# Will this change to a Trainium2 kernel pass its check?

The kernel runs 3 model parts in a row (starcoder3, gmlpb, pe) on the 8 cores of one Trainium2 chip. It is written with Tile and Bass and kept as a source tree under src/, which a build step joins into one file. The check builds it, runs it in the instruction-level simulator with the race detector on, and compares the outputs with a reference. The source before the change passes.

## The change

~~~diff
--- a/src/common/arena.py
+++ b/src/common/arena.py
@@ -7,7 +7,7 @@
     "turned": (2, 3),
     "mixed": 4,
     "beside": (5, 6, 7),
-    "first_norm": (0, 1, 2, 3),
+    "first_norm": (0, 1, 2, 3, 4),
     "queries": (0, 1, 2, 3, 4, 5),
     "rotation": (6, 7),
     "turn_a": (1, 2, 3),
--- a/src/common/attention.py
+++ b/src/common/attention.py
@@ -8,6 +8,7 @@
     def __init__(self, k, scores, weights, turned, banks, small):
         self.k, self.scores, self.weights, self.turned, self.banks, self.small = k, scores, weights, turned, banks, small
         self.count, self.out_credit, self.last = 0, {}, {}
+        self.outs = set()
     def begin(self, tile):
         k, width, keys = self.k, 128 * tile.n, tile.keys()
         scores = k.bank(self.scores.take(k.PE))[:, 0:width]
@@ -47,6 +48,7 @@
     def product(self, tile):
         k, pT = self.k, self.pT(tile)
         k.PE.wait(tile.ready, self.out_credit.get(tile.bank))
+        self.outs.add(tile.bank)
         for j in range(tile.n):
             last = k.pe.matmul(tile.out(), tile.value(j), pT[:, j, :], start=j == 0, stop=j == tile.n - 1)
         tile.done = k.PE.mark(last)
--- a/src/common/flip.py
+++ b/src/common/flip.py
@@ -13,10 +13,10 @@
     if on_act:
         return k.ACT.mark(k.act.activation(out, in_, ACT.Identity, bias=bias, scale=gain))
     return k.DVE.mark(k.dve.tensor_scalar(out, in_, gain, bias, OP.mult, OP.add))
-def turn_rows(k, own, n, blocks, ready, gain, bias, banks, on_act=False):
-    rows, bank = n.shape[0], banks.take(k.PE)
+def turn_rows(k, own, block, blocks, ready, gain, bias, banks, on_act=False):
+    rows, bank = own.shape[-1], banks.take(k.PE)
     k.PE.wait(ready)
-    view, turned = flip(k, bank, [n[:, b, :] for b in blocks], k.mem["ident"][:], rows)
+    view, turned = flip(k, bank, [block(b) for b in blocks], k.mem["ident"][:], rows)
     (k.ACT if on_act else k.DVE).wait(turned)
     for i, b in enumerate(blocks):
         point = affine_copy(k, on_act, own[:, i, :], view[:, i, :], gain(b), bias(b))
--- a/src/common/norm_rows.py
+++ b/src/common/norm_rows.py
@@ -1,11 +1,13 @@
 from src.common.kern import OP
 EPS = 1e-5
-def row_stats(k, x, stats, mv, ready=None, eps=EPS):
-    dve, (rows, width) = k.DVE, x.shape
-    n = width // 512
-    for i in range(n):
+def row_stats(k, pieces, stats, mv, ready=None, eps=EPS):
+    dve, n = k.DVE, len(pieces)
+    for i, piece in enumerate(pieces):
+        x = piece()
+        rows = x.shape[0]
         dve.wait(ready[i] if ready else None)
-        dve.mark(k.dve.bn_stats(stats[:rows, i, :], x[:, 512 * i : 512 * i + 512]))
+        last = k.dve.bn_stats(stats[:rows, i, :], x)
+    dve.mark(last)
     dve.wait_own()
     dve.mark(k.dve.bn_aggr(mv[:rows, :], stats[:rows, 0:n, :]))
     dve.wait_own()
@@ -14,14 +16,8 @@
     rows, cols = variance.shape
     k.POOL.wait(k.DVE.mark(k.dve.tensor_scalar(variance, variance, eps, None, OP.add)))
     return k.POOL.mark(k.pool.tensor_tensor(variance, variance, k.mem["minus_half"][:rows, :cols], OP.pow))
-def center_scale(k, out, x, mv, ready, pieces=1):
+def center_scale(k, out, x, mv, ready=None):
     k.DVE.wait(ready)
-    rows, width = x.shape
-    n = width // pieces
-    points = []
-    for i in range(pieces):
-        cols = slice(n * i, n * i + n)
-        args = mv[:rows, 0:1], mv[:rows, 1:2], OP.subtract, OP.mult
-        points.append(k.DVE.mark(k.dve.tensor_scalar(out[:, cols], x[:, cols], *args)))
-    return points
+    rows = x.shape[0]
+    return k.DVE.mark(k.dve.tensor_scalar(out, x, mv[:rows, 0:1], mv[:rows, 1:2], OP.subtract, OP.mult))
 
--- a/src/common/rows.py
+++ b/src/common/rows.py
@@ -1,10 +1,7 @@
 from concourse import bass
 P, OWN = 128, 16
-def own_rows(k, out, dram, tiles):
-    pairs = []
-    for n, t in enumerate(tiles):
-        pairs.append((out[OWN * n : OWN * n + OWN, :], dram[bass.ds(k.pid * OWN + P * t, OWN), :]))
-    return pairs
+def own_rows(k, dram, cols):
+    return dram.rearrange("(t q) f -> t q f", q=P)[:, bass.ds(k.pid * OWN, OWN), cols]
 def natural(by_core, first, n):
     cols = by_core[:, :, OWN * first : OWN * (first + n)]
     return cols.rearrange("q c (t p) -> q t c p", p=OWN)
--- a/src/common/setup.py
+++ b/src/common/setup.py
@@ -12,7 +12,8 @@
         at(f"vec{page}", [128, 128], F32, offset + 512 * page, ("start", "end"))
     at("small", [128, 64], F32, offset + 1024, ("start", "end"))
     at("minus_half", [128, 8], F32, offset + 1280, ("start", "end"))
-    return offset + 1312
+    at("scratch", [128, 8], F32, offset + 1312, ("start", "end"))
+    return offset + 1344
 def matrices(k):
     m = k.mem
     with section(k, "identity"):
@@ -37,6 +38,9 @@
         cols = k.vec.columns(name)
         point = k.ACT.mark(k.act.mul(cols, cols, factor))
     k.over(point, bank, f"vec{page}")
+def table(k, function):
+    with section(k, f"table_{function}"):
+        k.ACT.mark(k.act.activation(k.mem["scratch"][:, 0:1], k.mem["minus_half"][:, 0:1], function))
 def warm(k, n, name, bank=7):
     with section(k, f"warm_{name}"):
         for i in range(n):
--- a/src/common/weave.py
+++ b/src/common/weave.py
@@ -29,7 +29,6 @@
             next(it)
         att.over()
         banks.over(k)
-        for bank, point in att.out_credit.items():
-            k.over(point, bank)
-        k.over([(line, line.count, k.section_id) for line in (k.PE, k.ACT) if line.count], mix)
+        ends = [(line, line.count, k.section_id) for line in (k.PE, k.ACT) if line.count]
+        k.over(ends, mix, *(bank for bank in att.outs if bank in k.touched))
 
--- a/src/gmlpb/rows.py
+++ b/src/gmlpb/rows.py
@@ -7,15 +7,15 @@
 def stats(k, b, x):
     with section(k, f"gm_rowstats{b}"):
         small = k.mem["small"]
-        row_stats(k, x(), small[0:ROWS, 0:6].rearrange("p (n s) -> p n s", s=6), small[0:ROWS, 48:50])
+        row_stats(k, [x], small[0:ROWS, 0:6].rearrange("p (n s) -> p n s", s=6), small[0:ROWS, 48:50])
 def turn(k, b, x):
     m = k.mem
     with section(k, f"gm_turn{b}"):
         turns = Ring([0])
-        (ready,) = center_scale(k, m["gm_rows_n"][:], x(), m["small"][0:ROWS, 48:50], None)
+        ready = center_scale(k, m["gm_rows_n"][:], x(), m["small"][0:ROWS, 48:50])
         gain, bias = (lambda i: k.vec(f"gm_g_a{b}", i)), (lambda i: k.vec(f"gm_b_a{b}", i))
-        n = m["gm_rows_n"][:].rearrange("r (k p) -> r k p", p=128)
-        k.over(turn_rows(k, m["gm_h_own"], n, range(KT), ready, gain, bias, turns), "gm_h_own")
+        block = lambda i: m["gm_rows_n"][:, 128 * i : 128 * i + 128]
+        k.over(turn_rows(k, m["gm_h_own"], block, range(KT), ready, gain, bias, turns), "gm_h_own")
         turns.over(k)
 def add_bias(k, b, x):
     with section(k, f"gm_bias{b}"):
--- a/src/pe/enter.py
+++ b/src/pe/enter.py
@@ -6,17 +6,17 @@
     with section(k, "pe_stats"):
         small = k.mem["small"]
         stats_ = small[:, 0:6].rearrange("p (n s) -> p n s", s=6)
-        row_stats(k, k.mem["gm_y"][0:ROWS, :], stats_, small[:, 48:50])
+        row_stats(k, [lambda: k.mem["gm_y"][0:ROWS, :]], stats_, small[:, 48:50])
 def norm(k):
     m = k.mem
     with section(k, "pe_in"):
-        (ready,) = center_scale(k, m["pe_n"][:], m["gm_y"][0:ROWS, :], m["small"][:, 48:50], None)
+        ready = center_scale(k, m["pe_n"][:], m["gm_y"][0:ROWS, :], m["small"][:, 48:50])
         points, gain, bias = [], (lambda i: k.vec("pe_g_a", i)), (lambda i: k.vec("pe_b_a", i))
-        n, banks = m["pe_n"][:].rearrange("r (k p) -> r k p", p=P), Ring([0, 1])
+        block, banks = (lambda i: m["pe_n"][:, P * i : P * i + P]), Ring([0, 1])
         for half in range(2):
             own = m["pe_h_own"][:, 4 * half : 4 * half + 4, :]
             shifted = [(lambda i, f=f: f(4 * half + i)) for f in (gain, bias)]
-            points.append(turn_rows(k, own, n, range(4), ready, *shifted, banks, on_act=half == 1))
+            points.append(turn_rows(k, own, block, range(4), ready, *shifted, banks, on_act=half == 1))
         banks.over(k)
         k.over(points, "pe_h_own")
 def tables(k):
--- a/src/pe/layer.py
+++ b/src/pe/layer.py
@@ -1,15 +1,17 @@
 from src.common.exchange import meeting
+from src.common.kern import ACT
 from src.common.order import Ring, section
 from src.common.parts import Parts
 from src.common.root import LastOutput, Output
+from src.common.setup import table
 from src.gmlpb import rows
 from src.pe import attend, enter, loads, mlp, owned, qkv
 from src.pe.config import COLS, TILES
 def early_loads(k):
     k.stream.send([loads.tables(k), loads.w_qkv(k), loads.weights(k, "o")])
 def late_loads(k):
+    k.stream.send([loads.repeated(k, "pe_scales", ("ls_a", "ls_m")), loads.repeated(k, "pe_bias", ("b_o", "b_down"))])
     k.stream.send([loads.weights(k, "up"), loads.weights(k, "down")])
-    k.stream.send([loads.repeated(k, "pe_scales", ("ls_a", "ls_m")), loads.repeated(k, "pe_bias", ("b_o", "b_down"))])
 def send_parts(k, meet):
     for t in range(TILES):
         meet.scatter_rows(k.mem[f"pe_recv{t}"][:], k.mem[f"pe_part{t}"][:])
@@ -30,6 +32,7 @@
     k.rest.fill("pe_h")
     late_loads(k)
     qkv.run(k)
+    table(k, ACT.Exp)
     k.rest.fill("pe_qkv")
     recv = [m[f"pe_recv{t}"][:] for t in range(TILES)]
     high = [k.rest.output(range(2)), k.rest.output(range(2, 5))]
@@ -46,6 +49,7 @@
             owned.norm(k, ready, turns)
             sums.over(k)
             turns.over(k)
+        table(k, ACT.Gelu_apprx_tanh)
         meet.gather_turned(m["pe_h2"][:], m["pe_h2_own"])
         owned.base(k, 1, lambda cols: m["pe_x4"][:, cols])
         k.rest.fill("pe_h2")
--- a/src/pe/owned.py
+++ b/src/pe/owned.py
@@ -26,13 +26,15 @@
 def norm(k, ready, turns):
     m, small = k.mem, k.mem["small"]
     mv, last = small[:, 50:52], {}
-    rstd = row_stats(k, m["pe_x4"][:], small[:, 12:24].rearrange("p (n s) -> p n s", s=6), mv, ready)
-    scaled = center_scale(k, m["pe_n2"][:], m["pe_x4"][:], mv, rstd, pieces=2)
+    half = [lambda name, i=i: m[name][:, 512 * i : 512 * i + 512] for i in range(2)]
+    pieces = [lambda i=i: half[i]("pe_x4") for i in range(2)]
+    rstd = row_stats(k, pieces, small[:, 12:24].rearrange("p (n s) -> p n s", s=6), mv, ready)
+    scaled = [center_scale(k, half[i]("pe_n2"), half[i]("pe_x4"), mv, rstd) for i in range(2)]
     gain, bias = (lambda b: k.vec("pe_g_m", b)), (lambda b: k.vec("pe_b_m", b))
     for g in range(2):
         own, blocks = m["pe_h2_own"][:, 4 * g : 4 * g + 4, :], range(4 * g, 4 * g + 4)
-        n = m["pe_n2"][:].rearrange("r (k p) -> r k p", p=128)
-        point = turn_rows(k, own, n, blocks, scaled[g], gain, bias, turns, on_act=g == 1)
+        block = lambda b: m["pe_n2"][:, 128 * b : 128 * b + 128]
+        point = turn_rows(k, own, block, blocks, scaled[g], gain, bias, turns, on_act=g == 1)
         last[point[0]] = point
     k.over(list(last.values()), "pe_h2_own")
     assert KT == 8
--- a/src/starcoder3/config.py
+++ b/src/starcoder3/config.py
@@ -5,7 +5,10 @@
 KT = WIDTH // P
 TILES, WINDOW_TILES = 5, 4
 UP_BLOCKS = HIDDEN // CORES // P
-GROUPS = (5, 5, 7, 7)
+PIECE = 6
+PIECES = KT // PIECE
+GROUPS = (5, 5, 5, 5, 4)
+LAST = len(GROUPS) - 1
 HALF = KT // 2
 COLS = WIDTH // 512
 ROWS = 16 * TILES
@@ -18,6 +21,10 @@
         self.at = slice(first, first + n)
 A, B = Chunk("A", 0, 2), Chunk("B", 2, 3)
 CHUNKS = (A, B)
+def piece(rows, g):
+    return rows[:, P * PIECE * g : P * PIECE * (g + 1)]
+def block(rows, b):
+    return piece(rows, b // PIECE).rearrange("r (p j) -> r j p", j=PIECE)[:, b % PIECE, :]
 def group_of(groups):
     return [(g, i) for g, n in enumerate(groups) for i in range(n)]
 
--- a/src/starcoder3/layer.py
+++ b/src/starcoder3/layer.py
@@ -2,7 +2,8 @@
 from src.common.exchange import meeting
 from src.common.order import Ring, section
 from src.common.parts import Parts
-from src.common.setup import warm
+from src.common.kern import ACT
+from src.common.setup import table, warm
 from src.gmlpb import layer as gm_layer
 from src.gmlpb import loads as gm_loads
 from src.gmlpb import positions as gm_positions
@@ -10,9 +11,9 @@
 from src.gmlpb.config import OWN as GM_OWN
 from src.pe import loads as pe_loads
 from src.starcoder3 import attend, down, kv, ln1, loads, q, residual, up
-from src.starcoder3.config import A, B, COLS, TILES, UP_BLOCKS
+from src.starcoder3.config import A, B, COLS, LAST, TILES, UP_BLOCKS
 def first_loads(k):
-    k.stream.send([loads.rows(k)])
+    k.stream.send(loads.rows(k))
     k.side_stream.send([loads.affine(k), loads.vectors(k), loads.rotation(k), loads.bias_kv(k)])
     k.stream.send([load for g in range(4) for load in loads.w_kv(k, g)])
     k.stream.send([loads.w_q(k, g) for g in range(4)], max_dma_last_dim=768)
@@ -22,8 +23,9 @@
     k.stream.send([(name, dmas)] + gm_loads.biases(k))
 def queries(k):
     m = k.mem
-    with meeting(k, [m[f"sc_h{g}"][:] for g in range(4)] + [m["sc_k_raw"][:], m["sc_v"][:]]) as meet:
-        warm(k, 34, "start")
+    with meeting(k, [m[f"sc_h{g}"][:] for g in range(LAST + 1)] + [m["sc_k_raw"][:], m["sc_v"][:]]) as meet:
+        table(k, ACT.Exp)
+        warm(k, 28, "start")
         ln1.affine(k)
         ln1.run(k)
         ln1.send(k, meet)
@@ -31,13 +33,14 @@
         kv.send(k, meet)
         ln1.vectors(k)
         ln1.tables(k)
-    k.stream.hold(["sc_h3"])
+    k.stream.hold([f"sc_h{LAST}"])
     k.stream.send(loads.residual(k))
-    k.stream.send([loads.w_o(k, h) for h in range(3)] + [loads.w_up(k, g) for g in range(4)])
+    k.stream.send([loads.w_o(k, h) for h in range(3)] + [loads.w_up(k, g) for g in range(3)])
     other_vectors(k)
     for c in (A, B):
         residual.add_bias(k, c, "b_o")
     q.run(k)
+    k.stream.send([loads.w_up(k, 3)])
 def attention(k):
     m, woven = k.mem, attend.Woven(k)
     outs = [m[f"sc_recv{t}"][:] for t in range(TILES)] + [m[f"sc_h2{c.name}{half}"][:] for c in (A, B) for half in range(2)]
@@ -80,6 +83,7 @@
     for b in range(2):
         gm_positions.permute(k, b)
 def sum_b(k):
+    table(k, ACT.Gelu_apprx_tanh)
     with section(k, "sc_sumB"):
         sums = Ring(BANKS["sums_b"])
         for j in range(COLS):
--- a/src/starcoder3/ln1.py
+++ b/src/starcoder3/ln1.py
@@ -1,33 +1,41 @@
 from src.common.arena import BANKS
-from src.common.flip import turn_rows
+from src.common.flip import flip, turn_rows
 from src.common.norm_rows import center_scale, row_stats
 from src.common.order import Ring, section
 from src.common.setup import turn_vectors
-from src.starcoder3.config import GROUPS, KT, P, SCALE, TILES, TOKENS
+from src.starcoder3.config import GROUPS, P, PIECE, PIECES, SCALE, TILES, TOKENS, block, piece
 def run(k):
     m = k.mem
     with section(k, "sc_stats"):
         small = m["small"]
         stats, mv = small[:, 0:36].rearrange("p (n s) -> p n s", s=6), small[:, 48:50]
-        row_stats(k, m["sc_x"][:], stats, mv)
+        row_stats(k, [lambda i=i: m[f"sc_x_{i // 3}"][:, 512 * (i % 3) : 512 * (i % 3) + 512] for i in range(6)], stats, mv)
     with section(k, "sc_ln1"):
-        n, banks, first = m["sc_n"], Ring(BANKS["first_norm"]), 0
-        scaled = center_scale(k, n[:], m["sc_x"][:], m["small"][:, 48:50], None, pieces=2)
+        n, banks, first, scaled = m["sc_n"], Ring(BANKS["first_norm"]), 0, []
+        gain, bias = (lambda b: k.affine("g_a", b)), (lambda b: k.affine("b_a", b))
         for g, blocks in enumerate(GROUPS):
-            gain, bias = (lambda b: k.affine("g_a", b)), (lambda b: k.affine("b_a", b))
-            own, view = m[f"sc_h_own{g}"], n[:].rearrange("r (p k) -> r k p", k=KT)
-            point = turn_rows(k, own, view, range(first, first + blocks), scaled, gain, bias, banks, on_act=g in (1, 3))
+            tiles = range(first, first + blocks)
+            while len(scaled) < min(PIECES, -(-tiles.stop // PIECE) + (g == 0)):
+                i = len(scaled)
+                x = piece(m[f"sc_x_{i // 2}"][:], i % 2)
+                scaled.append(center_scale(k, piece(n[:], i), x, m["small"][:, 48:50]))
+            own, ready = m[f"sc_h_own{g}"], scaled[(tiles.stop - 1) // PIECE]
+            point = turn_rows(k, own, lambda b: block(n[:], b), tiles, ready, gain, bias, banks, on_act=g in (1, 3))
             k.over(point, f"sc_h_own{g}")
             first += blocks
         banks.over(k)
 def affine(k):
     with section(k, "sc_affine"):
-        k.POOL.mark(k.pool.tensor_copy(k.mem["sc_affine"][:], k.mem["sc_affine_raw"][:]))
+        raw = k.mem["sc_affine_raw"][:].rearrange("r (p j) -> r j p", j=PIECE)
+        view, turned = flip(k, 5, [raw[:, j, :] for j in range(PIECE)], k.mem["ident"][:], 4 * PIECES)
+        out = k.mem["sc_affine"][:].rearrange("p i (g j) -> p i g j", j=PIECE)
+        k.ACT.wait(turned)
+        k.ACT.mark(k.act.copy(out, view.rearrange("p j (i g) -> p i g j", g=PIECES)))
 def vectors(k):
     with section(k, "sc_vectors"):
         turn_vectors(k, 0, 4, scaled=[("sc_b_q", SCALE)])
 def send(k, meet):
-    for g in range(4):
+    for g in range(len(GROUPS)):
         meet.gather_turned(k.mem[f"sc_h{g}"][:], k.mem[f"sc_h_own{g}"])
 def tables(k):
     m = k.mem
--- a/src/starcoder3/loads.py
+++ b/src/starcoder3/loads.py
@@ -1,18 +1,20 @@
 from src.common.rows import own_rows
-from src.starcoder3.config import A, B, P, TILES
-def tiles(dram):
-    return dram.rearrange("(p k) f -> p k f", p=P)
+from src.starcoder3.config import A, B, P, PIECE, PIECES, TILES, WIDTH
+def piece(dram, g):
+    return dram[P * PIECE * g : P * PIECE * (g + 1), :].rearrange("(p j) f -> p j f", p=P)
 def whole(k, name, source):
     return name, [(k.mem[name][:], source)]
 def rows(k):
-    return "sc_x", own_rows(k, k.mem["sc_x"], k.ins["starcoder3_x"], range(TILES))
+    half, x = WIDTH // 2, k.ins["starcoder3_x"]
+    return [(f"sc_x_{i}", [(k.mem[f"sc_x_{i}"][:], own_rows(k, x, slice(half * i, half * i + half)))]) for i in range(2)]
 def vectors(k):
     names = ("b_q", "b_up")
     return k.vec.loads(0, [("sc_" + name, "starcoder3_" + name) for name in names])
 def affine(k):
     out, pairs = k.mem["sc_affine_raw"], []
     for i, name in enumerate(("g_a", "b_a", "g_m", "b_m")):
-        pairs.append((out[:, i, :], k.ins["starcoder3_" + name].rearrange("(p k) -> p k", p=P)))
+        row = k.ins["starcoder3_" + name].rearrange("(g c) -> g c", g=PIECES)
+        pairs.append((out[PIECES * i : PIECES * (i + 1), :], row))
     return "sc_affine_raw", pairs
 def rotation(k):
     out = k.mem["sc_rot_raw"]
@@ -21,19 +23,20 @@
     out = k.mem["sc_bias_kv"]
     return "sc_bias_kv", [(out[:, 256 * i : 256 * i + 256], k.ins["starcoder3_" + n][:].unsqueeze(0)) for i, n in enumerate(("b_k", "b_v"))]
 def w_kv(k, g):
-    return [whole(k, f"sc_w{n}{g}", tiles(k.ins["starcoder3_w_" + n])[:, 6 * g : 6 * g + 6, :]) for n in "kv"]
+    return [whole(k, f"sc_w{n}{g}", piece(k.ins["starcoder3_w_" + n], g)) for n in "kv"]
 def w_q(k, g):
-    return whole(k, f"sc_wq{g}", tiles(k.ins["starcoder3_w_q"])[:, 6 * g : 6 * g + 6, :])
+    return whole(k, f"sc_wq{g}", piece(k.ins["starcoder3_w_q"], g))
 def w_up(k, g):
-    return whole(k, f"sc_wup{g}", tiles(k.ins["starcoder3_w_up"])[:, 6 * g : 6 * g + 6, :])
+    return whole(k, f"sc_wup{g}", piece(k.ins["starcoder3_w_up"], g))
 def w_o(k, h):
     return whole(k, f"sc_wo{h}", k.ins["starcoder3_w_o"][P * h : P * h + P, :])
 def w_down(k, b):
     return whole(k, f"sc_wdown{b}", k.ins["starcoder3_w_down"][P * b : P * b + P, :])
 def residual(k):
-    x, out = k.mem["sc_x"], []
+    out, half = [], WIDTH // 2
     for c in (A, B):
-        name, rows_ = f"sc_x1{c.name}", x[16 * c.first : 16 * c.first + c.rows, :]
-        out.append((name, [(k.mem[name][:], rows_)], "sc_x"))
+        name, rows_ = f"sc_x1{c.name}", slice(16 * c.first, 16 * c.first + c.rows)
+        pairs = [(k.mem[name][:, half * i : half * i + half], k.mem[f"sc_x_{i}"][rows_, :]) for i in range(2)]
+        out.append((name, pairs, "sc_x_0", "sc_x_1"))
     return out
 
--- a/src/starcoder3/plan.py
+++ b/src/starcoder3/plan.py
@@ -1,5 +1,5 @@
 from src.common.kern import BF16, F32
-from src.starcoder3.config import A, B, CHUNKS, COLS, GROUPS, HALF, HEADS, KT, ROWS, TILES, TOKENS, UP_BLOCKS, WIDTH
+from src.starcoder3.config import A, B, CHUNKS, COLS, GROUPS, HALF, HEADS, KT, P, PIECE, PIECES, ROWS, TILES, TOKENS, UP_BLOCKS, WIDTH
 SLOT = 6144
 RA, RB, RC, RD, RE, RF, S = 0, 31232, 61952, 92672, 129536, 147968, 166400
 def place(k, s):
@@ -31,7 +31,7 @@
         at(f"sc_high_recv{t}", [128, 512 * (COLS - 1)], BF16, RD + 5120 * t, ("gm_0", "end"))
     at("sc_affine", [128, 4, KT], F32, places["end"] + 2560, ("start", "sc_upA"))
     at("vec_rows1", [128, 128], BF16, places["end"] + 2944, ("start", "sc_upA"))
-    at("sc_affine_raw", [128, 4, KT], BF16, RC + 4 * SLOT + 1280, ("start", "sc_ln1"))
+    at("sc_affine_raw", [4 * PIECES, P * PIECE], BF16, RC + 4 * SLOT + 1280, ("start", "sc_ln1"))
     at("sc_y0", [ROWS, 512], BF16, places["end"], ("gm_0", "end"))
     return places
 def weights(at):
@@ -39,20 +39,21 @@
         at(f"sc_wk{g}", [128, 6, 256], BF16, RB + SLOT * g, ("start", "sc_kv"))
         at(f"sc_wv{g}", [128, 6, 256], BF16, RB + SLOT * g + 3072, ("start", "sc_kv"))
         at(f"sc_wq{g}", [128, 6, 384], BF16, RE + 4608 * g, ("start", "sc_q"))
-        at(f"sc_wup{g}", [128, 6, 768], BF16, RD + 9216 * g, ("start", "sc_upB"))
+        at(f"sc_wup{g}", [128, 6, 768], BF16, RD + 9216 * g, ("sc_att" if g == 3 else "start", "sc_upB"))
     for h in range(HEADS):
         at(f"sc_wo{h}", [128, WIDTH], BF16, RF + SLOT * h, ("start", "sc_collectA"))
     for b in range(UP_BLOCKS):
         base, first = (RE, "sc_att") if b < 3 else (RF, "sc_upA")
         at(f"sc_wdown{b}", [128, WIDTH], BF16, base + SLOT * (b % 3), (first, "gm_1"))
 def first_norm(at):
-    at("sc_x", [ROWS, WIDTH], BF16, RC, ("start", "sc_ln1"))
+    at("sc_x_0", [ROWS, WIDTH // 2], BF16, RC, ("start", "sc_ln1"))
+    at("sc_x_1", [ROWS, WIDTH // 2], BF16, RB + 4 * SLOT, ("start", "sc_ln1"))
     at("sc_n", [ROWS, WIDTH], BF16, RC + SLOT, ("start", "sc_ln1"))
-    own, all_ = RC + 2 * SLOT, RA
+    own, slots = RC + 2 * SLOT, (RA, RA + 6400, RA + 12800, RA + 22016, RD + 27648)
     for g, n in enumerate(GROUPS):
         at(f"sc_h_own{g}", [128, n, ROWS], BF16, own, ("start", "sc_kv"))
-        at(f"sc_h{g}", [128, 8, n, ROWS], BF16, all_ + 256 * (g == 3), ("start", "sc_q"))
-        own, all_ = own + 160 * n, all_ + 1280 * n
+        at(f"sc_h{g}", [128, 8, n, ROWS], BF16, slots[g], ("start", "sc_q"))
+        own += 160 * n
     at("sc_k_rows", [ROWS, 256], BF16, RC + 2 * SLOT + 3840, ("start", "sc_kv"))
     at("sc_k_dup", [128, 8, ROWS], BF16, RC + 2 * SLOT + 4352, ("start", "sc_kv"))
     at("sc_v_dup", [ROWS, 8, 128], BF16, RC + 3 * SLOT, ("start", "sc_kv"))
--- a/src/starcoder3/q.py
+++ b/src/starcoder3/q.py
@@ -2,7 +2,7 @@
 from src.common.order import Ring, section
 from src.common.rope import Rotation
 from src.common.rows import by_tile, natural
-from src.starcoder3.config import CHUNKS, GROUPS, HEADS, KT, P, SCALE
+from src.starcoder3.config import CHUNKS, GROUPS, HEADS, KT, LAST, P, SCALE
 def group(k, pair, g):
     m, (head, c, bank) = k.mem, pair
     out, first = by_tile(k.bank(bank)[:, 0 : c.size]), sum(GROUPS[:g])
@@ -16,7 +16,7 @@
     m = k.mem
     with section(k, "sc_q"):
         pairs = [(head, c, BANKS["queries"][2 * head + i]) for head in range(HEADS) for i, c in enumerate(CHUNKS)]
-        for g in range(3):
+        for g in range(LAST):
             for pair in pairs:
                 group(k, pair, g)
         raws, banks = Ring([f"sc_raw{i}" for i in range(3)]), Ring(BANKS["rotation"])
@@ -28,7 +28,7 @@
         for pair in pairs + [None]:
             if pair:
                 head, c, bank = pair
-                ready, psum = group(k, pair, 3), k.bank(bank)[:, 0 : c.size]
+                ready, psum = group(k, pair, LAST), k.bank(bank)[:, 0 : c.size]
             if begun:
                 (h, b), (raw, at, point) = begun
                 raws.at = at
--- a/src/starcoder3/residual.py
+++ b/src/starcoder3/residual.py
@@ -3,7 +3,7 @@
 from src.common.kern import OP
 from src.common.norm_rows import center_scale, inverse_root
 from src.common.order import Ring, section
-from src.starcoder3.config import HALF, KT, WIDTH
+from src.starcoder3.config import HALF, PIECE, WIDTH, block, piece
 def add_bias(k, chunk, name):
     x1, row = k.mem[f"sc_x1{chunk.name}"], k.ins["starcoder3_" + name][:].unsqueeze(0)
     k.pool.dma_start(out=x1[:], in_=row.to_broadcast([chunk.rows, WIDTH]), accum_op=OP.add, max_dma_last_dim=3072)
@@ -21,22 +21,21 @@
         k.DVE.mark(k.dve.bn_aggr(mv[:rows, :], k.mem["small"][:rows, 16:52].rearrange("p (n s) -> p n s", s=6)))
         k.DVE.wait_own()
         inverse_root(k, mv[:rows, 1:2])
-def scale(k, chunk):
+def scale(k, chunk, half):
     x1, n, mv = k.mem[f"sc_x1{chunk.name}"], k.mem[f"sc_n2{chunk.name}"], k.mem["small"][:, 52:54]
-    return center_scale(k, n[:], x1[:], mv, None, pieces=3)
+    return [center_scale(k, piece(n[:], g), piece(x1[:], g), mv) for g in (2 * half, 2 * half + 1)]
 def turn(k, chunk, half, ready, banks):
     own, n, points = k.mem[f"sc_h2{chunk.name}_own{half}"], k.mem[f"sc_n2{chunk.name}"], []
     gain, bias = (lambda b: k.affine("g_m", b)), (lambda b: k.affine("b_m", b))
     for i in range(2):
-        blocks = range(HALF * half + 6 * i, HALF * half + 6 * i + 6)
-        piece, view = own[:, 6 * i : 6 * i + 6, :], n[:].rearrange("r (p k) -> r k p", k=KT)
-        points.append(turn_rows(k, piece, view, blocks, ready, gain, bias, banks, i == 1))
+        blocks, out = range(HALF * half + PIECE * i, HALF * half + PIECE * (i + 1)), own[:, PIECE * i : PIECE * (i + 1), :]
+        points.append(turn_rows(k, out, lambda b: block(n[:], b), blocks, ready[i], gain, bias, banks, on_act=i == 0))
     k.over(points, f"sc_h2{chunk.name}_own{half}")
 def turn_and_send(k, chunk, meet, free, pieces=lambda half: None):
     name, banks = chunk.name, Ring(free)
     for half in range(2):
         with section(k, f"sc_turn{name}{half}"):
-            scaled = scale(k, chunk) if half == 0 else None
+            scaled = scale(k, chunk, half)
             pieces(half)
             turn(k, chunk, half, scaled, banks)
             banks.over(k)
~~~

## Review

The diff moves the load of sc_wup3 behind q.run, places sc_h4 at RD + 27648 where sc_wup3 (RD + 9216 * 3) also lies, and splits sc_x. In which order does src/starcoder3/layer.py issue stream loads, holds and sections around queries and attention?

~~~text
$ cat -n src/starcoder3/layer.py | sed -n '1,75p'
1	from src.common.arena import BANKS
2	from src.common.exchange import meeting
3	from src.common.order import Ring, section
4	from src.common.parts import Parts
5	from src.common.setup import warm
6	from src.gmlpb import layer as gm_layer
7	from src.gmlpb import loads as gm_loads
8	from src.gmlpb import positions as gm_positions
9	from src.gmlpb.config import BLOCKS as GM_BLOCKS
10	from src.gmlpb.config import OWN as GM_OWN
11	from src.pe import loads as pe_loads
12	from src.starcoder3 import attend, down, kv, ln1, loads, q, residual, up
13	from src.starcoder3.config import A, B, COLS, TILES, UP_BLOCKS
14	def first_loads(k):
15	    k.stream.send([loads.rows(k)])
16	    k.side_stream.send([loads.affine(k), loads.vectors(k), loads.rotation(k), loads.bias_kv(k)])
17	    k.stream.send([load for g in range(4) for load in loads.w_kv(k, g)])
18	    k.stream.send([loads.w_q(k, g) for g in range(4)], max_dma_last_dim=768)
19	def other_vectors(k):
20	    name, dmas = k.vec.loads(1, gm_loads.vectors(k) + pe_loads.vectors(k))
21	    dmas += k.vec.own_loads(1, gm_loads.own_vectors(k), GM_BLOCKS, GM_OWN)
22	    k.stream.send([(name, dmas)] + gm_loads.biases(k))
23	def queries(k):
24	    m = k.mem
25	    with meeting(k, [m[f"sc_h{g}"][:] for g in range(4)] + [m["sc_k_raw"][:], m["sc_v"][:]]) as meet:
26	        warm(k, 34, "start")
27	        ln1.affine(k)
28	        ln1.run(k)
29	        ln1.send(k, meet)
30	        kv.run(k)
31	        kv.send(k, meet)
32	        ln1.vectors(k)
33	        ln1.tables(k)
34	    k.stream.hold(["sc_h3"])
35	    k.stream.send(loads.residual(k))
36	    k.stream.send([loads.w_o(k, h) for h in range(3)] + [loads.w_up(k, g) for g in range(4)])
37	    other_vectors(k)
38	    for c in (A, B):
39	        residual.add_bias(k, c, "b_o")
40	    q.run(k)
41	def attention(k):
42	    m, woven = k.mem, attend.Woven(k)
43	    outs = [m[f"sc_recv{t}"][:] for t in range(TILES)] + [m[f"sc_h2{c.name}{half}"][:] for c in (A, B) for half in range(2)]
44	    with meeting(k, outs) as meet:
45	        woven.run("sc_att0", 11)
46	        attend.send(k, meet, [0, 1])
47	        def sum_piece(mixed, j):
48	            residual.collect_piece(k, A, j, woven.banks)
49	        woven.run("sc_att1", 2)
50	        woven.extra = [lambda mixed, j=j: sum_piece(mixed, j) for j in range(COLS)]
51	        woven.parts.evacuate_by(("act",))
52	        woven.run("sc_att2", 1)
53	        attend.send(k, meet, [2])
54	        k.stream.hold(["sc_recv2"])
55	        k.stream.send([loads.w_down(k, b) for b in range(3)])
56	        woven.run("sc_att3", 2)
57	        residual.norm(k, A)
58	        woven.run("sc_att4", 1)
59	        parts = Parts(k, Ring(BANKS["rest"]), ("act",))
60	        def last_pieces(half):
61	            attend.project(k, parts, TILES - 1, half)
62	            parts.banks.over(k)
63	        residual.turn_and_send(k, A, meet, BANKS["turn_a"], last_pieces)
64	        with section(k, "sc_att5"):
65	            for j in range(2, COLS):
66	                attend.project(k, parts, TILES - 1, j)
67	            parts.banks.over(k)
68	        attend.send(k, meet, range(3, TILES))
69	        residual.add_bias(k, A, "b_down")
70	        gm_layer.vectors(k)
71	        up.blocks(k, A, 0)
72	        sum_b(k)
73	        up.blocks(k, A, 1, range(3))
74	        residual.turn_and_send(k, B, meet, BANKS["turn_b"])
75	        up.blocks(k, A, 1, range(3, UP_BLOCKS))
~~~

src/starcoder3/layer.py lines 34 to 40 hold the stream on sc_h3 and send residual, w_o and w_up before q.run; the change sends sc_wup3 after it. What does the stream behind these send and hold names wait for? A likely home is src/common/stream.py.

~~~text
$ cat -n src/common/stream.py | sed -n '1,60p'
1	class Stream:
2	    def __init__(self, k, name, engine, depth):
3	        self.k, self.name, self.engine, self.turn = k, name, engine, 0
4	        self.held = k.tc.alloc_semaphore(f"{name}_held")
5	        self.ring = [k.tc.alloc_semaphore(f"{name}{i}") for i in range(depth)]
6	    def hold(self, names):
7	        done = {}
8	        with self.k.tc.tile_critical(name=f"{self.name}_hold{self.turn}", done=done):
9	            tensors = [self.k.mem[x][:] for x in names]
10	            self.engine.keepalive_nop([self.engine.lower_ap(x) for x in tensors])
11	            self.engine.nop().then_inc(self.held, 1)
12	            done[(self.held, 1)] = tensors
13	    def send(self, loads, **how):
14	        assert len(loads) <= len(self.ring)
15	        done = {}
16	        with self.k.tc.tile_critical(name=f"{self.name}_{self.turn}", done=done):
17	            for name, dmas, *sources in loads:
18	                sem = self.ring[self.turn % len(self.ring)]
19	                self.turn += 1
20	                for out, in_ in dmas:
21	                    self.engine.dma_start(out=out, in_=in_, **how).then_inc(sem, 16)
22	                done[(sem, 16 * len(dmas))] = [self.k.mem[x][:] for x in (name, *sources)]
~~~

src/starcoder3/layer.py lines 35 to 40 put add_bias and q.run after the loads, and the diff gives sc_x_1 and sc_h4 new places and sc_wup3 a later start of its lifetime. Where does src/starcoder3/plan.py place every neighbour of RD, RB + 4 * SLOT and RA, and between which sections?

~~~text
$ cat -n src/starcoder3/plan.py | sed -n '1,80p'
1	from src.common.kern import BF16, F32
2	from src.starcoder3.config import A, B, CHUNKS, COLS, GROUPS, HALF, HEADS, KT, ROWS, TILES, TOKENS, UP_BLOCKS, WIDTH
3	SLOT = 6144
4	RA, RB, RC, RD, RE, RF, S = 0, 31232, 61952, 92672, 129536, 147968, 166400
5	def place(k, s):
6	    at = k.mem.place
7	    weights(at)
8	    first_norm(at)
9	    for i, c in enumerate(CHUNKS):
10	        at(f"sc_x1{c.name}", [c.rows, WIDTH], BF16, s + 6144 * i, ("start", "end"))
11	    s += 12288
12	    at("sc_bias_kv", [1, 512], BF16, s, ("start", "sc_kv"))
13	    places = {"bias0": s, "att": s + 4096, "mix": s + 16640, "h2own": s + 20480, "end": s + 24320}
14	    attention(at, places)
15	    for h in range(2):
16	        at(f"sc_h2A_own{h}", [128, HALF, A.rows], BF16, places["bias0"] + 2048 + 768 * h, ("sc_collectA", "sc_upA"))
17	        own = places["end"] + 3200 if h else places["h2own"] + 2560
18	        at(f"sc_h2B_own{h}", [128, HALF, B.rows], BF16, own, ("sc_collectA", "sc_upA"))
19	        at(f"sc_h2A{h}", [128, 8, HALF, A.rows], BF16, RA + 6400 * h, ("sc_collectA", "sc_upA"))
20	        at(f"sc_h2B{h}", [128, 8, HALF, B.rows], BF16, RA + 12800 + 9216 * h, ("sc_collectA", "sc_upB"))
21	    at("sc_hidA", [128, UP_BLOCKS, 256], BF16, places["att"], ("sc_upA", "gm_1"))
22	    at("sc_hidB", [128, UP_BLOCKS, 384], BF16, places["att"] + 3072, ("sc_upA", "pe_in"))
23	    at("sc_n2A", [A.rows, WIDTH], BF16, RB, ("sc_collectA", "sc_collectA"))
24	    at("sc_n2B", [48, WIDTH], BF16, RB + SLOT, ("sc_collectA", "sc_upA"))
25	    for t in range(TILES):
26	        at(f"sc_part{t}", [128, WIDTH], BF16, RB + SLOT * t, ("sc_att", "sc_att" if t < 2 else "sc_collectA"))
27	        at(f"sc_recv{t}", [128, WIDTH], BF16, RC + SLOT * t, ("sc_att", "sc_collectA"))
28	        at(f"sc_low_part{t}", [128, 512], BF16, RB + SLOT * t, ("sc_upB", "gm_0"))
29	        at(f"sc_low_recv{t}", [128, 512], BF16, RC + SLOT * t, ("sc_upA", "gm_0"))
30	        at(f"sc_high_part{t}", [128, 512 * (COLS - 1)], BF16, RB + SLOT * t + 1024, ("gm_0", "pe_in"))
31	        at(f"sc_high_recv{t}", [128, 512 * (COLS - 1)], BF16, RD + 5120 * t, ("gm_0", "end"))
32	    at("sc_affine", [128, 4, KT], F32, places["end"] + 2560, ("start", "sc_upA"))
33	    at("vec_rows1", [128, 128], BF16, places["end"] + 2944, ("start", "sc_upA"))
34	    at("sc_affine_raw", [128, 4, KT], BF16, RC + 4 * SLOT + 1280, ("start", "sc_ln1"))
35	    at("sc_y0", [ROWS, 512], BF16, places["end"], ("gm_0", "end"))
36	    return places
37	def weights(at):
38	    for g in range(4):
39	        at(f"sc_wk{g}", [128, 6, 256], BF16, RB + SLOT * g, ("start", "sc_kv"))
40	        at(f"sc_wv{g}", [128, 6, 256], BF16, RB + SLOT * g + 3072, ("start", "sc_kv"))
41	        at(f"sc_wq{g}", [128, 6, 384], BF16, RE + 4608 * g, ("start", "sc_q"))
42	        at(f"sc_wup{g}", [128, 6, 768], BF16, RD + 9216 * g, ("start", "sc_upB"))
43	    for h in range(HEADS):
44	        at(f"sc_wo{h}", [128, WIDTH], BF16, RF + SLOT * h, ("start", "sc_collectA"))
45	    for b in range(UP_BLOCKS):
46	        base, first = (RE, "sc_att") if b < 3 else (RF, "sc_upA")
47	        at(f"sc_wdown{b}", [128, WIDTH], BF16, base + SLOT * (b % 3), (first, "gm_1"))
48	def first_norm(at):
49	    at("sc_x", [ROWS, WIDTH], BF16, RC, ("start", "sc_ln1"))
50	    at("sc_n", [ROWS, WIDTH], BF16, RC + SLOT, ("start", "sc_ln1"))
51	    own, all_ = RC + 2 * SLOT, RA
52	    for g, n in enumerate(GROUPS):
53	        at(f"sc_h_own{g}", [128, n, ROWS], BF16, own, ("start", "sc_kv"))
54	        at(f"sc_h{g}", [128, 8, n, ROWS], BF16, all_ + 256 * (g == 3), ("start", "sc_q"))
55	        own, all_ = own + 160 * n, all_ + 1280 * n
56	    at("sc_k_rows", [ROWS, 256], BF16, RC + 2 * SLOT + 3840, ("start", "sc_kv"))
57	    at("sc_k_dup", [128, 8, ROWS], BF16, RC + 2 * SLOT + 4352, ("start", "sc_kv"))
58	    at("sc_v_dup", [ROWS, 8, 128], BF16, RC + 3 * SLOT, ("start", "sc_kv"))
59	    at("sc_rot_raw", [128, 2, TILES, 64], BF16, RC + 3 * SLOT + 2048, ("start", "sc_ln1"))
60	    at("vec_rows0", [128, 128], BF16, RC + 3 * SLOT + 4608, ("start", "sc_q"))
61	    at("sc_k_raw", [128, 8, ROWS], BF16, RC + 4 * SLOT, ("start", "sc_q"))
62	def attention(at, places):
63	    s = places["att"]
64	    at("sc_q", [128, HEADS, TOKENS], BF16, s, ("sc_q", "sc_att"))
65	    at("sc_kT", [128, TOKENS], BF16, s + 3840, ("sc_q", "sc_att"))
66	    at("sc_v", [128, TILES, 128], BF16, s + 5120, ("sc_kv", "sc_att"))
67	    for i in range(3):
68	        at(f"sc_p{i}", [128, 512], BF16, s + 6400 + 1024 * i, ("sc_att", "sc_att"))
69	        at(f"sc_pT{i}", [128, 512], BF16, s + 9472 + 1024 * i, ("sc_att", "sc_att"))
70	        at(f"sc_raw{i}", [128, 384], BF16, s + 6400 + 768 * i, ("sc_q", "sc_q"))
71	    for i in range(4):
72	        at(f"sc_turn{i}", [128, 384], BF16, s + 8704 + 768 * i, ("sc_q", "sc_q"))
73	    at("sc_mix", [128, HEADS, TOKENS], BF16, places["mix"], ("sc_att", "sc_collectA"))
74	    at("sc_cos", [128, TOKENS], BF16, places["h2own"], ("start", "sc_q"))
75	    at("sc_sin", [128, TOKENS], BF16, places["h2own"] + 1280, ("start", "sc_q"))
~~~

src/common/stream.py lines 17 to 22 end each load on a ring semaphore listed in done, and the diff places sc_h4 at RD + 27648 on bytes of sc_wup3, kept apart by lifetime. Which files define section, over, touched, bank, mark, wait_own and place, and which code uses out_credit?

~~~text
$ grep -rnE 'def (section|over|bank|mark|wait|wait_own|place|flip|take|keys|begin|gather_turned|__getitem__|warm)\b|touched|out_credit|\.outs\b|Stream\(|class ' src
src/starcoder3/config.py:12:class Chunk:
src/starcoder3/plan.py:5:def place(k, s):
src/starcoder3/rest.py:8:class Rest:
src/starcoder3/rest.py:52:        out = k.outs[0][128 * tiles.start : 128 * tiles.stop, 512:]
src/starcoder3/attend.py:26:class Woven:
src/pe/layer.py:18:    y1 = Output(k, "y1", lambda t: m["gm_y"][16 * t : 16 * t + 16, :], 512, k.outs[1][:, :], range(4))
src/pe/layer.py:20:    y2 = LastOutput(k, halves, lambda t, cols: m[f"pe_y{cols.start // 512}"][16 * t : 16 * t + 16, :], k.outs[2], range(TILES))
src/pe/plan.py:4:def place(k, places):
src/schedule.py:15:    k.stream, k.side_stream = Stream(k, "sp", k.sp, 12), Stream(k, "act", k.act, 5)
src/common/flip.py:2:def flip(k, bank, blocks, ident, width):
src/common/parts.py:1:class Parts:
src/common/kern.py:9:class Kern:
src/common/kern.py:11:        self.tc, self.nc, self.ins, self.outs = tc, tc.nc, ins, outs
src/common/kern.py:15:        self.section_id, self.touched, self.listed = 0, None, None
src/common/kern.py:22:        if self.touched is not None:
src/common/kern.py:23:            self.touched[name] = tensor
src/common/kern.py:24:    def over(self, points, *names):
src/common/kern.py:32:    def bank(self, i):
src/common/arena.py:20:class Placed:
src/common/arena.py:23:    def __getitem__(self, key):
src/common/arena.py:26:class Arena:
src/common/arena.py:32:    def place(self, name, shape, dtype, offset, life):
src/common/arena.py:41:    def __getitem__(self, name):
src/common/stream.py:1:class Stream:
src/common/order.py:2:class Line:
src/common/order.py:6:    def mark(self, instruction):
src/common/order.py:10:    def wait(self, *points):
src/common/order.py:16:    def wait_own(self):
src/common/order.py:18:class Ring:
src/common/order.py:21:    def take(self, writer):
src/common/order.py:28:    def over(self, k):
src/common/order.py:33:def section(k, name):
src/common/order.py:37:    k.touched, k.listed, done = {}, {}, {}
src/common/order.py:40:        for name, tensor in k.touched.items():
src/common/order.py:47:    k.touched = k.listed = None
src/common/setup.py:6:def place(k, offset):
src/common/setup.py:40:def warm(k, n, name, bank=7):
src/common/weave.py:23:                mixed[u] = att.out_credit[before.bank] = k.ACT.mark(k.act.copy(out, psum))
src/common/weave.py:32:        for bank, point in att.out_credit.items():
src/common/root.py:2:class Output:
(56 lines in all)
~~~

The grep placed section, Ring and Line in src/common/order.py, over and bank in src/common/kern.py, Placed in src/common/arena.py, and the sp stream depth of 12 in src/schedule.py line 15. What does a section hand to later users for each touched tile, and what do mark, wait and wait_own count?

~~~text
$ cat -n src/common/order.py | sed -n '1,60p'
1	from contextlib import contextmanager
2	class Line:
3	    def __init__(self, k, engine, name):
4	        self.k, self.engine, self.count = k, engine, 0
5	        self.sem = k.tc.alloc_semaphore(name)
6	    def mark(self, instruction):
7	        instruction.then_inc(self.sem, 1)
8	        self.count += 1
9	        return self, self.count, self.k.section_id
10	    def wait(self, *points):
11	        for point in points:
12	            if isinstance(point, list):
13	                self.wait(*point)
14	            elif point and point[2] == self.k.section_id:
15	                self.engine.wait_ge(point[0].sem, point[1])
16	    def wait_own(self):
17	        self.engine.wait_ge(self.sem, self.count)
18	class Ring:
19	    def __init__(self, buffers):
20	        self.buffers, self.credit, self.turn, self.at = list(buffers), [None] * len(buffers), 0, 0
21	    def take(self, writer):
22	        self.at = self.turn % len(self.buffers)
23	        self.turn += 1
24	        writer.wait(self.credit[self.at])
25	        return self.buffers[self.at]
26	    def free(self, points, at=None):
27	        self.credit[self.at if at is None else at] = points
28	    def over(self, k):
29	        for name, points in zip(self.buffers, self.credit):
30	            if points:
31	                k.over(points, name)
32	@contextmanager
33	def section(k, name):
34	    k.section_id += 1
35	    for line in k.lines:
36	        line.count = 0
37	    k.touched, k.listed, done = {}, {}, {}
38	    with k.tc.tile_critical(name=name, done=done):
39	        yield
40	        for name, tensor in k.touched.items():
41	            points = k.listed.get(name) or [(line, line.count) for line in k.lines if line.count]
42	            for point in points:
43	                done.setdefault((point[0].sem, point[1]), []).append(tensor[:])
44	        for line in k.lines:
45	            if line.count:
46	                done.setdefault((line.sem, line.count), [])
47	    k.touched = k.listed = None
~~~

src/common/order.py, printed above, reads k.touched and k.listed; the diff passes bank 5 to flip in affine and takes the tiles there through k.mem. What do Kern.over and Kern.bank in src/common/kern.py record in touched and listed, and which bank dtype do they give?

~~~text
$ cat -n src/common/kern.py | sed -n '1,60p'
1	from concourse import mybir
2	from src.common.arena import Arena
3	from src.common.order import Line
4	BF16, F32 = mybir.dt.bfloat16, mybir.dt.float32
5	OP, ACT = mybir.AluOpType, mybir.ActivationFunctionType
6	AX = mybir.AxisListType
7	CORES = 8
8	EVERYONE = [list(range(CORES))]
9	class Kern:
10	    def __init__(self, tc, ins, outs):
11	        self.tc, self.nc, self.ins, self.outs = tc, tc.nc, ins, outs
12	        nc = tc.nc
13	        self.pe, self.act, self.dve, self.pool, self.sp = nc.tensor, nc.scalar, nc.vector, nc.gpsimd, nc.sync
14	        self.pid = nc.sync.partition_id()
15	        self.section_id, self.touched, self.listed = 0, None, None
16	        self.mem = Arena(nc, self.touch)
17	        self.banks = [nc.alloc_psum_tensor(f"bank{i}", [128, 512], F32) for i in range(8)]
18	        engines = (("pe", nc.tensor), ("act", nc.scalar), ("dve", nc.vector), ("pool", nc.gpsimd))
19	        self.lines = [Line(self, engine, name + "_line") for name, engine in engines]
20	        self.PE, self.ACT, self.DVE, self.POOL = self.lines
21	    def touch(self, name, tensor):
22	        if self.touched is not None:
23	            self.touched[name] = tensor
24	    def over(self, points, *names):
25	        points = points if isinstance(points, list) else [points]
26	        if all(point[2] == self.section_id for point in points):
27	            for name in names:
28	                self.listed[name] = points
29	    def affine(self, name, tile):
30	        i = ("g_a", "b_a", "g_m", "b_m").index(name)
31	        return self.mem["sc_affine"][:, i, tile : tile + 1]
32	    def bank(self, i):
33	        self.touch(i, self.banks[i])
34	        return self.banks[i][:]
35	    def bank16(self, i):
36	        return self.bank(i).bitcast(BF16)
~~~

The grep found Arena.place at line 32 and Arena.__getitem__ at line 41 of src/common/arena.py; place takes the new ranges of sc_h4 and sc_x_1 and the new lifetime of sc_wup3. Does the arena check lifetimes of an older tile and a newer one at the same bytes?

~~~text
$ cat -n src/common/arena.py | sed -n '1,80p'
1	import math
2	from concourse import mybir
3	from src.stages import WHEN
4	SLAB = 207 * 1024
5	BANKS = {
6	    "scores": (0, 1),
7	    "turned": (2, 3),
8	    "mixed": 4,
9	    "beside": (5, 6, 7),
10	    "first_norm": (0, 1, 2, 3),
11	    "queries": (0, 1, 2, 3, 4, 5),
12	    "rotation": (6, 7),
13	    "turn_a": (1, 2, 3),
14	    "hidden": (0, 1, 2, 3, 4, 5),
15	    "sums_b": (6, 7),
16	    "turn_b": (0, 1, 6, 7),
17	    "low": (4, 5, 6),
18	    "rest": (6, 7),
19	}
20	class Placed:
21	    def __init__(self, name, handle, touch):
22	        self.name, self.handle, self.touch, self.shape = name, handle, touch, handle.shape
23	    def __getitem__(self, key):
24	        self.touch(self.name, self.handle)
25	        return self.handle[key]
26	class Arena:
27	    def __init__(self, nc, touch):
28	        self.nc, self.touch = nc, touch
29	        self.base = -(-nc.sbuf_base // 32) * 32
30	        nc.alloc_sbuf_tensor("arena", [128, SLAB], mybir.dt.uint8)
31	        self.placed, self.tensors = [], {}
32	    def place(self, name, shape, dtype, offset, life):
33	        size, life = math.prod(shape[1:]) * mybir.dt.size(dtype), (WHEN[life[0]], WHEN[life[1]])
34	        assert offset % 32 == 0 and offset + size <= SLAB, (name, offset, size)
35	        for other, at, length, lives in self.placed:
36	            apart = at + length <= offset or offset + size <= at or lives[1] < life[0] or life[1] < lives[0]
37	            assert apart, f"{name} {offset, size, life} meets {other} {at, length, lives}"
38	        self.placed.append((name, offset, size, life))
39	        handle = self.nc.alloc_sbuf_tensor_at(name, list(shape), dtype, offset=self.base + offset)
40	        self.tensors[name] = Placed(name, handle, self.touch)
41	    def __getitem__(self, name):
42	        return self.tensors[name]
~~~

Sections name touched tiles in done, with over shortening the point; Arena lines 32 to 38 assert lifetimes. Open hazards: sc_wup3 overwriting sc_h4 early, ring semaphore reuse after shifted turns, a fifth gather, bank 5 and 4 sharing, scratch moving offsets, unmarked bn_stats, DMA shape of own_rows. In src/starcoder3/q.py, which point releases sc_h4?

~~~text
$ cat -n src/starcoder3/q.py | sed -n '1,60p'
1	from src.common.arena import BANKS
2	from src.common.order import Ring, section
3	from src.common.rope import Rotation
4	from src.common.rows import by_tile, natural
5	from src.starcoder3.config import CHUNKS, GROUPS, HEADS, KT, P, SCALE
6	def group(k, pair, g):
7	    m, (head, c, bank) = k.mem, pair
8	    out, first = by_tile(k.bank(bank)[:, 0 : c.size]), sum(GROUPS[:g])
9	    for i in range(GROUPS[g]):
10	        kt = first + i
11	        w = m[f"sc_wq{kt // 6}"][:, kt % 6, P * head : P * head + P]
12	        moving = natural(m[f"sc_h{g}"][:, :, i, :], c.first, c.n)
13	        product = k.pe.matmul(out, w, moving, start=kt == 0, stop=kt == KT - 1)
14	    return k.PE.mark(product)
15	def run(k):
16	    m = k.mem
17	    with section(k, "sc_q"):
18	        pairs = [(head, c, BANKS["queries"][2 * head + i]) for head in range(HEADS) for i, c in enumerate(CHUNKS)]
19	        for g in range(3):
20	            for pair in pairs:
21	                group(k, pair, g)
22	        raws, banks = Ring([f"sc_raw{i}" for i in range(3)]), Ring(BANKS["rotation"])
23	        rotation = Rotation(k, "half_turn", raws, [f"sc_turn{i}" for i in range(4)], banks)
24	        for c in CHUNKS:
25	            raw, cols = natural(m["sc_k_raw"][:], c.first, c.n), c.cols
26	            rotation.finish(m["sc_kT"][:, cols], raw, None, m["sc_cos"][:, cols], m["sc_sin"][:, cols], by_tile)
27	        begun = None
28	        for pair in pairs + [None]:
29	            if pair:
30	                head, c, bank = pair
31	                ready, psum = group(k, pair, 3), k.bank(bank)[:, 0 : c.size]
32	            if begun:
33	                (h, b), (raw, at, point) = begun
34	                raws.at = at
35	                out = m["sc_q"][:, h, b.cols]
36	                rotation.finish(out, raw, point, m["sc_cos"][:, b.cols], m["sc_sin"][:, b.cols])
37	            if pair:
38	                raw, point = rotation.start(psum, ready, k.vec("sc_b_q", head), SCALE)
39	                begun = (head, c), (raw, raws.at, point)
40	                k.over(point, bank)
41	        banks.over(k)
~~~

Lines 15 to 41 of src/starcoder3/q.py list only banks through over, so sc_h4 stays in done until every line's final count of sc_q. The hazard left there is how the stream's sc_wup3 block waits for that count. What do the docs say of tile_critical and done?

~~~text
$ grep -rnE 'tile_critical|done=|keepalive_nop|sem_clear|clears? .*semaphore|semaphore.* (clear|reuse)|in program order|in-order|same name|unique' docs
(library or docs, not printed)
~~~

The grep pointed to docs/trainium-docs/programming-models/02-tile.md lines 118 to 173: the values in done are counted from the entry of each section, so several sections may list one semaphore. On those lines, who must wait at a section's entry or exit, and when may a shared semaphore be met by different increments?

~~~text
$ cat -n docs/trainium-docs/programming-models/02-tile.md | sed -n '116,176p'
(library or docs, not printed)
~~~

For sections with done=, 02-tile.md line 154 says that tensors which alloc_sbuf_tensor_at put on shared bytes under different names, with no handle built by the kernel itself, have their accesses ordered like overlapping ones to a single tensor, both in code that lies in no body and where a body is entered or left; line 157 says that an increment of a listed semaphore waits until the count of the previous section is complete; line 174 leaves increments from other cores to a handshake of the kernel. The import at layer.py line 2 leads to src/common/exchange.py: how many gather semaphores exist?

~~~text
$ cat -n src/common/exchange.py | sed -n '1,80p'
1	from contextlib import contextmanager
2	from concourse import mybir
3	from concourse.libnrt import PhysicalAddress, get_dma_mask_from_physical, logical_to_physical_core_id
4	from src.common.kern import CORES, EVERYONE
5	class Meeting:
6	    def __init__(self, k, cc):
7	        self.k, self.cc, self.turn = k, cc, 0
8	    def to_root(self, out, pieces):
9	        sem = self.cc.sems[self.turn]
10	        self.turn += 1
11	        for arm in self.k.tc.SwitchCoreId([mybir.EngineType.Pool]):
12	            rank = arm.logical % CORES
13	            places = [logical_to_physical_core_id(arm.logical - rank + r, arm.node_id_4) for r in range(CORES)]
14	            root = PhysicalAddress.from_phys(places[0], node_id=arm.node_id_4)
15	            masks = [get_dma_mask_from_physical(place, places[0]) for place in places]
16	            target = dict(remote_sem=sem, pid=root.pnc, routing_id=root.rid, dma_engine_mask=masks[rank])
17	            for piece, rows in pieces:
18	                self.cc.remote_dma(piece(rank), rows, **target)
19	            if rank == 0:
20	                arrivals = sum(bin(mask).count("1") for mask in masks) * len(pieces)
21	                self.cc.wait_inc(sem, arrivals, acquire=[out])
22	    def exchange(self, out, mine, whole=None, **pattern):
23	        sem = self.cc.sems[self.turn]
24	        self.turn += 1
25	        n = self.cc.remote_dma_broadcast_einops(out, mine, remote_sem=sem, **pattern)
26	        self.cc.wait_inc(sem, n, acquire=[out if whole is None else whole])
27	    def gather(self, out, mine, pattern):
28	        self.exchange(out, mine, repeat=pattern)
29	    def scatter(self, out, mine, pattern):
30	        self.exchange(out, mine, rearrange=pattern)
31	    def gather_turned(self, all_, own):
32	        self.gather(all_.rearrange("q c b t -> q c (b t)"), own[:].rearrange("q b t -> q (b t)"), "R q f -> S q R f")
33	    def scatter_rows(self, received, parts):
34	        self.scatter(received, parts, "R (S p) f -> S (R p) f")
35	@contextmanager
36	def meeting(k, outs, stream=None, n=None):
37	    with k.tc.collective(replica_groups=EVERYONE, shared_outs=outs, sems=n or len(outs), stream=stream) as cc:
38	        one = Meeting(k, cc)
39	        yield one
40	        assert one.turn == (n or len(outs)), "a semaphore of the meeting is not used"
~~~

Lines 37 to 40 of src/common/exchange.py give one semaphore per listed output and assert the number of turns, so five gathers and two further outputs meet seven. Still open are other users of the changed signatures and groupings, bytes behind the moved offset, and the bank of flip. Which callers and placements does src/ hold for these?

~~~text
$ grep -rnE 'group_of\(|own_rows\(|center_scale\(|row_stats\(|turn_rows\(|setup\.place|= place\(|\.place\(k|"sc_x"|sc_wup|sc_h\{|sc_h_own|place\(k, |bank16\(|GROUPS\[|HALF\b.*%|"ident"|RC \+ 4|RB \+ 4|RD \+ |"start", "sc_att|"sc_att": ' src
src/starcoder3/config.py:21:def group_of(groups):
src/starcoder3/layer.py:25:    with meeting(k, [m[f"sc_h{g}"][:] for g in range(4)] + [m["sc_k_raw"][:], m["sc_v"][:]]) as meet:
src/starcoder3/kv.py:10:        for kt, (g, i) in enumerate(group_of(GROUPS)):
src/starcoder3/kv.py:13:                product = k.pe.matmul(out, m[f"sc_h_own{g}"][:, i, :], w, start=False, stop=which == 1 and kt == KT - 1)
src/starcoder3/kv.py:19:        view, turned = flip(k, TURNED, [rows[:, 128 * g : 128 * g + 128] for g in range(2)], m["ident"][:], ROWS)
src/starcoder3/q.py:8:    out, first = by_tile(k.bank(bank)[:, 0 : c.size]), sum(GROUPS[:g])
src/starcoder3/q.py:9:    for i in range(GROUPS[g]):
src/starcoder3/q.py:12:        moving = natural(m[f"sc_h{g}"][:, :, i, :], c.first, c.n)
src/starcoder3/plan.py:5:def place(k, s):
src/starcoder3/plan.py:31:        at(f"sc_high_recv{t}", [128, 512 * (COLS - 1)], BF16, RD + 5120 * t, ("gm_0", "end"))
src/starcoder3/plan.py:34:    at("sc_affine_raw", [128, 4, KT], BF16, RC + 4 * SLOT + 1280, ("start", "sc_ln1"))
src/starcoder3/plan.py:42:        at(f"sc_wup{g}", [128, 6, 768], BF16, RD + 9216 * g, ("start", "sc_upB"))
src/starcoder3/plan.py:49:    at("sc_x", [ROWS, WIDTH], BF16, RC, ("start", "sc_ln1"))
src/starcoder3/plan.py:53:        at(f"sc_h_own{g}", [128, n, ROWS], BF16, own, ("start", "sc_kv"))
src/starcoder3/plan.py:54:        at(f"sc_h{g}", [128, 8, n, ROWS], BF16, all_ + 256 * (g == 3), ("start", "sc_q"))
src/starcoder3/plan.py:61:    at("sc_k_raw", [128, 8, ROWS], BF16, RC + 4 * SLOT, ("start", "sc_q"))
src/starcoder3/up.py:11:        w = m[f"sc_wup{kt // 6}"][:, kt % 6, P * b : P * b + P]
src/starcoder3/loads.py:8:    return "sc_x", own_rows(k, k.mem["sc_x"], k.ins["starcoder3_x"], range(TILES))
src/starcoder3/loads.py:28:    return whole(k, f"sc_wup{g}", tiles(k.ins["starcoder3_w_up"])[:, 6 * g : 6 * g + 6, :])
src/starcoder3/loads.py:34:    x, out = k.mem["sc_x"], []
src/starcoder3/loads.py:37:        out.append((name, [(k.mem[name][:], rows_)], "sc_x"))
src/starcoder3/ln1.py:12:        row_stats(k, m["sc_x"][:], stats, mv)
src/starcoder3/ln1.py:15:        scaled = center_scale(k, n[:], m["sc_x"][:], m["small"][:, 48:50], None, pieces=2)
src/starcoder3/ln1.py:18:            own, view = m[f"sc_h_own{g}"], n[:].rearrange("r (p k) -> r k p", k=KT)
src/starcoder3/ln1.py:19:            point = turn_rows(k, own, view, range(first, first + blocks), scaled, gain, bias, banks, on_act=g in (1, 3))
src/starcoder3/ln1.py:20:            k.over(point, f"sc_h_own{g}")
src/starcoder3/ln1.py:31:        meet.gather_turned(k.mem[f"sc_h{g}"][:], k.mem[f"sc_h_own{g}"])
src/starcoder3/ln1.py:36:            view = k.bank16(4 + i)[:, 0:TOKENS].rearrange("d (j p) -> d j p", p=P)
src/starcoder3/ln1.py:40:                    turned = k.pe.transpose(view[64 * half : 64 * half + 64, j, :], block, m["ident"][:])
src/starcoder3/residual.py:26:    return center_scale(k, n[:], x1[:], mv, None, pieces=3)
src/starcoder3/residual.py:33:        points.append(turn_rows(k, piece, view, blocks, ready, gain, bias, banks, i == 1))
src/pe/owned.py:29:    rstd = row_stats(k, m["pe_x4"][:], small[:, 12:24].rearrange("p (n s) -> p n s", s=6), mv, ready)
src/pe/owned.py:30:    scaled = center_scale(k, m["pe_n2"][:], m["pe_x4"][:], mv, rstd, pieces=2)
src/pe/owned.py:35:        point = turn_rows(k, own, n, blocks, scaled[g], gain, bias, turns, on_act=g == 1)
src/pe/plan.py:4:def place(k, places):
src/pe/plan.py:14:    at("pe_cos", [128, TOKENS], BF16, RC + 4 * SLOT, ("gm_1", "pe_in"))
src/pe/plan.py:15:    at("pe_sin", [128, TOKENS], BF16, RC + 4 * SLOT + 1024, ("gm_1", "pe_in"))
src/pe/plan.py:36:    at("pe_t", [ROWS, WIDTH], F32, RD + 25600, ("pe_mid", "pe_mlp"))
src/pe/plan.py:37:    at("pe_n2", [ROWS, WIDTH], BF16, RD + 29696, ("pe_mid", "pe_mid"))
src/pe/plan.py:40:        at(f"pe_y{j}", [ROWS, 512], BF16, RD + 31744 + 1024 * j, ("pe_mlp", "end"))
(71 lines in all)
~~~

The last grep showed kv.py line 10 and q.py lines 8 and 9 following GROUPS, and up.py line 11 splitting sc_wup by six. It cut 71 lines to 40, so it did not show the setup placement, the body of flip or other callers. These stay open with the DMA shape of own_rows.

## Verdict

1. The change regroups the first norm into five groups, lays features out in pieces of 768 rows, splits sc_x and sends sc_wup3 after q.run.
2. sc_h4 (8 * 4 * 80 * 2 = 5120 bytes at RD + 27648) now shares bytes with sc_wup3 (RD + 9216 * 3). Before, there was no sc_h4, and the four sc_h tiles lay apart from sc_wup3. Now q.py lists no sc_h tile through over, so order.py lines 40 to 45 release sc_h4 at the final counts of sc_q; arena.py line 39 places both with alloc_sbuf_tensor_at under different names and both sections have done=, so 02-tile.md lines 153 and 154 put the write of the load, which comes later, behind that as one to an alias.
3. Blocking: 02-tile.md line 157 makes an increment on a ring semaphore that sections with done= list wait until the count of the previous section is complete. In layer.py the load stands behind q.run, and q.py reads no sc_wup3, so no cycle shows.
4. Fifth gather: exchange.py lines 23, 24, 37 and 40 give each exchange its own semaphore; 5 + 2 = 7 outputs match.
5. sc_x_1 ends at RB + 24576 + 3072, short of RC; stream.py line 22 lists both sources for later overwrites.
6. Layout: kv.py line 10, q.py lines 8 to 12 and up.py line 11 follow GROUPS and pieces of six, as gain, bias and weights do.
7. Open: own_rows' 3-D source against a 2-D target, the shifted offset, repeated table section names and unmarked bn_stats. The sharing in step 2 weighs most and is ordered; the open points likely hold.

Forecast: passes.

## The check

~~~text
tile_stack_starcoder3_gmlpb_pe.py: 50 modules, 1834 lines
Relative error of output 0 in the simulator: 5.286e-03
Relative error of output 1 in the simulator: 7.846e-03
Relative error of output 2 in the simulator: 8.315e-03
1 passed
~~~

## What the pass rests on

The check passed with relative errors from 5.286e-03 to 8.315e-03, so the order of sc_wup3 behind the readers of sc_h4 held in this run, though the pass does not say why. Which lines of the changed src/starcoder3/layer.py hold q.run and the late send of sc_wup3, and which sends precede them?

~~~text
$ cat -n src/starcoder3/layer.py | sed -n '22,48p'
22	    dmas += k.vec.own_loads(1, gm_loads.own_vectors(k), GM_BLOCKS, GM_OWN)
23	    k.stream.send([(name, dmas)] + gm_loads.biases(k))
24	def queries(k):
25	    m = k.mem
26	    with meeting(k, [m[f"sc_h{g}"][:] for g in range(LAST + 1)] + [m["sc_k_raw"][:], m["sc_v"][:]]) as meet:
27	        table(k, ACT.Exp)
28	        warm(k, 28, "start")
29	        ln1.affine(k)
30	        ln1.run(k)
31	        ln1.send(k, meet)
32	        kv.run(k)
33	        kv.send(k, meet)
34	        ln1.vectors(k)
35	        ln1.tables(k)
36	    k.stream.hold([f"sc_h{LAST}"])
37	    k.stream.send(loads.residual(k))
38	    k.stream.send([loads.w_o(k, h) for h in range(3)] + [loads.w_up(k, g) for g in range(3)])
39	    other_vectors(k)
40	    for c in (A, B):
41	        residual.add_bias(k, c, "b_o")
42	    q.run(k)
43	    k.stream.send([loads.w_up(k, 3)])
44	def attention(k):
45	    m, woven = k.mem, attend.Woven(k)
46	    outs = [m[f"sc_recv{t}"][:] for t in range(TILES)] + [m[f"sc_h2{c.name}{half}"][:] for c in (A, B) for half in range(2)]
47	    with meeting(k, outs) as meet:
48	        woven.run("sc_att0", 11)
~~~

Lines 36 to 43 show sc_wup3 sent on the stream after q.run, behind residual, w_o, the first three w_up loads and the other vectors. The sending order is what lets Tile place the load behind sc_q's reads of sc_h4. With lines 42 and 43 swapped and nothing else changed, how does the check end?

The send of sc_wup3 stands after q.run, so Tile sees sc_q read sc_h4 first and orders the load into the shared bytes from RD + 27648 behind those reads. With the send ahead of q.run, Tile should order the load after the gather of sc_h4 and the reads of sc_q after the load. The matmuls of the last group in src/starcoder3/q.py would then read weights where sc_h4 stood, through a tensor that no longer owns the bytes. The order stays complete, so no race is expected.

~~~diff
--- a/src/starcoder3/layer.py
+++ b/src/starcoder3/layer.py
@@ -39,8 +39,8 @@
     other_vectors(k)
     for c in (A, B):
         residual.add_bias(k, c, "b_o")
+    k.stream.send([loads.w_up(k, 3)])
     q.run(k)
-    k.stream.send([loads.w_up(k, 3)])
 def attention(k):
     m, woven = k.mem, attend.Woven(k)
     outs = [m[f"sc_recv{t}"][:] for t in range(TILES)] + [m[f"sc_h2{c.name}{half}"][:] for c in (A, B) for half in range(2)]
~~~

Likely a bad read: the build should succeed, and the simulator should stop in sc_q at a matmul that reads sc_h4, with a message that its bytes were last written through sc_wup3; likely no deadlock and no race name.

~~~text
tile_stack_starcoder3_gmlpb_pe.py: 50 modules, 1834 lines
E   concourse.bass_interp.WorkerFailure: Worker process crashed during simulation: 1 (exit code 1), 2 (exit code 1), 4 (exit code 1), 5 (exit code 1), 7 (exit code 1), 8 (exit code 1)
E   Worker 1 raised RuntimeError: Attempt to read data for sbuf tensor timed_kernel/sc_h4_146 (id: 57) accessed memory that's potentially conflicting with
E     - timed_kernel/sc_wup3_124 (debug: Some(OpDebugInfo(OpDebugInfoData { op_name: None, tensorizer_id: None, filename: Some("tile_stack_starcoder3_gmlpb_pe.py"), lineno: Some(46), bass_funcname: Some("common_arena__Arena.place"), kernel_name: Some("test_tile_stack_starcoder3_gmlpb_pe:timed_kernel"), 
E    [len(self.mem_ids) = 233]
E   caused by RuntimeError: in instruction I-891: OpDebugInfo(OpDebugInfoData { op_name: None, tensorizer_id: None, filename: Some("tile_stack_starcoder3_gmlpb_pe.py"), lineno: Some(1568), bass_funcname: Some("starcoder3_q__group"), kernel_name: Some("test_tile_stack_starcoder3_gmlpb_pe:timed_kernel"), 
E   (The other workers' errors are in this exception's `raised`, and on stderr.)
1 failed
~~~

## Why

In the changed kernel, sc_h4 and sc_wup3 share bytes from RD + 27648. In src/starcoder3/layer.py the stream's send of sc_wup3 stands after q.run, whose section sc_q reads sc_h4 as the last group; this version passed. With those two lines swapped and nothing else changed, worker 1 raised in starcoder3_q__group: its read of sc_h4 found bytes potentially conflicting with sc_wup3, so the load had overwritten them before that read. That bears out that the pass rests on this order; the runs isolate neither the wait that enforces it nor the other parts of the change.

In these versions, sending sc_wup3 ahead of q.run held where its bytes lay apart from the sc_h tiles and failed where it shared them with sc_h4, while sending it after q.run held despite the sharing.

Read before the verdict: src/starcoder3/layer.py:1-75, src/common/stream.py:1-60, src/starcoder3/plan.py:1-80, src/common/order.py:1-60, src/common/kern.py:1-60, src/common/arena.py:1-80, src/starcoder3/q.py:1-60, docs/trainium-docs/programming-models/02-tile.md:116-176, src/common/exchange.py:1-80.
